# Will this change to a Trainium2 kernel pass its check?

The kernel runs 3 model parts in a row (qwen306, citri, f5) on the 8 cores of one Trainium2 chip. It is written with Tile and Bass and kept as a source tree under src/, which a build step joins into one file. The check builds it, runs it in the instruction-level simulator with the race detector on, and compares the outputs with a reference. The source before the change passes.

## The change

~~~diff
--- a/src/citri/output.py
+++ b/src/citri/output.py
@@ -2,23 +2,18 @@
 from src.common import kit
 from src.citri.config import CT
 from src.common.mm import turn_blocks
-from src.common.order import Section
 from src.qwen306 import late
 ACT = mybir.ActivationFunctionType
-def own_rows(k):
+def own_rows(k, s):
     nc, t, c, ar = k.nc, k.t, k.consts, k.arena
-    with Section(k, "own_rows") as s:
-        k.late.down(s, 0, 5)
-        k.late.down(s, 1, 3)
-        late.rows(k, s, 0, 64, 1)
-        turned = s.pe(turn_blocks(s, ar.bank16(6), [t["y1T"][:, i, :] for i in range(CT)]))
-        k.late.take(s, 0, 5)
-        k.late.take(s, 1, 3)
+    qwen = late.rows(k, s, 0, 64, 1)
+    turned = s.pe(turn_blocks(s, ar.bank16(6), [t["y1T"][:, i, :] for i in range(CT)]))
+    def take():
+        qwen()
         s.act.need(turned)
         m = s.act(nc.scalar.copy(t["y1all"][0:88, 0], ar.bank16(6)[0:88, 0:768]))
-        nc.scalar.preload_act_table(ACT.Exp)
         s.ends_at(m, t["y1all"], ar.psum[3])
-        s.ends_at(turned, t["y1T"], c.ident)
+    return take
 def rows(k):
     y = k.t["y1all"]
     return [(y[lo:hi], y[lo:hi, 0]) for lo, hi in ((0, 64), (72, 88))]
--- a/src/f5/attention.py
+++ b/src/f5/attention.py
@@ -1,6 +1,6 @@
 from concourse import mybir
 from src.common.mm import blocks, chain, cols, turn_blocks
-from src.common.norm import spread_rstd
+from src.common.norm import rstd_diagonal, spread
 from src.common.order import Section
 from src.common.warm import warm
 from src.f5.setup import scale_weights
@@ -11,27 +11,35 @@
     with Section(k, "f5_centre") as s:
         m = s.dve(nc.vector.scalar_tensor_tensor(out=f["hS"][:], in0=ar.bank(2)[:, 0:64].unsqueeze(1).to_broadcast([128, 6, 64]), scalar=-1.0, in1=k.t["y1T"][:, :, 0:64], op0=ALU.mult, op1=ALU.add))
         s.ends_at(m, f["hS"], ar.psum[1], k.t["y1T"])
-def norm(k):
+def norm(k, rows, fill):
     nc, f, ar = k.nc, k.f, k.arena
     with Section(k, "f5_norm") as s:
         k.late.project(s, "up", 2, 4)
         sq = s.act(nc.scalar.activation(f["sq"][:, 0:6, :], f["hS"][:], ACT.Square))
-        wide, m = spread_rstd(k, s, [f["sq"][:, i % 6, :] for i in range(KT)], [sq] * KT, 64, 1.0, EPS, 7, f["rs"], f["dg"])
+        rest = rstd_diagonal(k, s, [f["sq"][:, i % 6, :] for i in range(KT)], [sq] * KT, 64, 1.0, EPS, 7, f["rs"], f["dg"])
+        next(rest)
+        k.late.product(s, 2, 4)
+        take = rows(s)
+        wide, m = spread(k, s, f["dg"], 64, 7, next(rest))
         s.act.need(m)
         m = s.act(nc.scalar.copy(f["rsS"][:], wide))
         s.ends_at(m, f["rsS"], f["sq"], ar.psum[3], f["hS"])
-        k.late.product(s, 2, 4)
+        take()
+        nc.scalar.preload_act_table(ACT.Exp)
+        k.late.down(s, 0, 5)
+        k.late.take(s, 0, 5)
         marks = [s.dve(nc.vector.tensor_scalar(out=f["xb"][:, i, :], in0=k.t["y1T"][:, source(i), 0:64], scalar1=f["mb"][:, i : i + 1], scalar2=None, op0=ALU.add)) for i in range(KT)]
         s.ends_at(marks[-1], f["xb"], f["mb"], k.t["y1T"])
         s.ends_at(s.dve(nc.vector.memset(f["V"][:], 1.0)), f["V"])
         scale_weights(k, s)
+        s.sp.need(m)
+        k.stream.pump(s, fill)
 def qkv(k):
     with Section(k, "f5_qkv") as s:
         project_qkv(k, s)
 def project_qkv(k, s):
     nc, f, c, ar = k.nc, k.f, k.consts, k.arena
     item, loaded = k.stream.use(s, "fqkv")
-    warm(k, s, WARM["gather"], 5)
     s.pe.need(loaded)
     rstd = f["rsA"][:].rearrange("p r t -> p (r t)")
     biased, out = [], []
@@ -46,7 +54,7 @@
     def rope(j):
         s.pe.need(biased[j])
         m = s.pe(nc.tensor.matmul(ar.bank(3 + j), f["turn"][:], f["qb"][:, j, :], start=True, stop=True))
-        warm(k, s, WARM["turn"], 5)
+        k.late.down(s, 1, 7, ((1,), (2, 3))[j])
         s.dve.need(biased[j])
         a = s.dve(nc.vector.tensor_tensor(out=f["t1"][:, j, :], in0=f["qb"][:, j, :], in1=f["cosT"][:], op=ALU.mult))
         s.dve.need(m)
@@ -55,8 +63,8 @@
         out.append(s.dve(nc.vector.tensor_tensor(out=f["qkT"][:, j, :], in0=f["t1"][:, j, :], in1=f["t2"][:, j, :], op=ALU.add)))
     ready = [s.pe(project(j)) for j in range(3)]
     s.sp.need(ready[0])
-    k.stream.pump(s, "fdown1")
-    warm(k, s, WARM["turn"], 5)
+    k.stream.pump(s, "fdown0")
+    k.late.down(s, 1, 7, (0,))
     k.stream.free(s, "fqkv", ready[2])
     s.ends_at(ready[2], f["hA"])
     bias(0, ready[0], 1.0)
@@ -64,6 +72,7 @@
     rope(0)
     rope(1)
     read = bias(2, ready[2], 1.0)
+    k.late.take(s, 1, 7)
     s.ends_at(read, f["rsA"])
     s.ends_at(out[1], *(f[n] for n in ("t1", "t2", "turn", "cosT", "sinT", "qkT")), ar.psum[2])
     s.ends_at(biased[2], f["bias"], f["qn"], f["qb"])
@@ -172,7 +181,6 @@
         return self.out[last]
 def attention(k):
     with Section(k, "f5_attention") as s:
-        done = Columns(k, s).run()
-        s.sp.need(done)
-        k.stream.pump(s, "fdown3")
+        k.stream.pump(s, "fdown1")
+        Columns(k, s).run()
 
--- a/src/f5/config.py
+++ b/src/f5/config.py
@@ -5,7 +5,7 @@
 EPS = 1e-6
 SCALE = 0.125
 PARTS, WIDE = 4, 256
-WARM = {"square": 4, "gather": 8, "turn": 3, "fill": 3, "mix": 12}
+WARM = {"square": 4, "fill": 3, "mix": 12}
 SHIFT_A, SCALE_A, GATE_A, SHIFT_M, SCALE_M, GATE_M = range(6)
 def source(i):
     return i % 6
--- a/src/f5/mlp.py
+++ b/src/f5/mlp.py
@@ -32,6 +32,7 @@
             m = chain(s, cols(bank, i % 2, 64), [(cols(blocks(wo[r // 4][0].t, 4)[:, r % 4, :], i), f["mA"][:, r, :]) for r in range(KT)])
             if i == 0:
                 s.sp.need(s.pe(m))
+                k.stream.pump(s, "fdown3")
         last = s.pe(m)
         s.dve.need(last)
         for i in pair:
--- a/src/f5/plan.py
+++ b/src/f5/plan.py
@@ -63,5 +63,5 @@
     wo = [(f"fwo{j}", 4096, [(cut(4), rows(ins["f5_w_o"][512 * j : 512 * (j + 1), :]))]) for j in range(2)]
     up = [(f"fup{j}", 4096, [(cut(8), rows(ins["f5_w_up"][:, 512 * j : 512 * (j + 1)]))]) for j in range(4)]
     down = [(f"fdown{j}", 4096, [(cut(4), rows(ins["f5_w_down"][512 * j : 512 * (j + 1), :]))]) for j in range(4)]
-    return mod, [qkv, wo[0], up[0], wo[1], *up[1:], *down]
+    return mod, [qkv, *wo, *up, *down]
 
--- a/src/qwen306/late.py
+++ b/src/qwen306/late.py
@@ -40,10 +40,10 @@
         m = s.dve(self.k.nc.vector.scalar_tensor_tensor(out=hid[:, 4 * g : 4 * g + 4, :].rearrange("p k n -> p (k n)"), in0=self.sil(g)[:], scalar=0.5, in1=self.four(bank), op0=ALU.mult, op1=ALU.mult))
         s.ends_at(m, hid, self.sil(g), self.k.arena.psum[bank // 2])
         return m
-    def down(self, s, half, bank):
+    def down(self, s, half, bank, tiles=range(4)):
         k, hid = self.k, self.k.q["hidL"]
         items = [k.stream.use(s, f"down{j}")[0].t for j in range(HT // 4)]
-        for i in range(4):
+        for i in tiles:
             pairs = [(cols(blocks(items[kk // 4], 4)[:, kk % 4, :], 4 * half + i), hid[:, kk, :]) for kk in range(HT)]
             m = chain(s, cols(k.arena.bank(bank), i, N), pairs)
         m = self.mark(s, ("down", half), s.pe(m))
@@ -64,16 +64,18 @@
     s.pe.need(ready)
     wide = k.arena.bank16(bank)
     done = s.pe(turn_blocks(s, wide, [q["y0T"][:, kk, 0:hi] for kk in range(KT)]))
-    s.act.need(done)
-    for i, (c0, c1) in enumerate(PIECES):
-        m = s.act(nc.scalar.copy(q[f"y0all{i}"][lo:hi, 0], wide[lo:hi, c0:c1]))
-        s.ends_at(m, q[f"y0all{i}"])
     s.ends_at(done, q["y0T"], k.consts.ident)
-    s.ends_at(m, k.arena.psum[bank // 2])
+    def take():
+        s.act.need(done)
+        for i, (c0, c1) in enumerate(PIECES):
+            m = s.act(nc.scalar.copy(q[f"y0all{i}"][lo:hi, 0], wide[lo:hi, c0:c1]))
+            s.ends_at(m, q[f"y0all{i}"])
+        s.ends_at(m, k.arena.psum[bank // 2])
+    return take
 def finish(k):
     nc, q = k.nc, k.q
     with Section(k, "qwen_late") as s:
         m = s.dve(nc.vector.tensor_tensor(out=q["y0T"][:, :, EARLY:128], in0=q["xL"][:], in1=q["partRL"][:], op=ALU.add))
         s.ends_at(m, q["xL"], q["partRL"])
-        rows(k, s, 64, 128, 6, m)
+        rows(k, s, 64, 128, 6, m)()
 
--- a/src/schedule.py
+++ b/src/schedule.py
@@ -57,10 +57,9 @@
     mod = (f["mod"][:].rearrange("p (r f) -> p r f", r=8), f["modS"][:], "R p f -> S p R f")
     with exchange(k, t["parts"][:], mod[0], sems=2) as x:
         block(k, 0)
-        k.stream.fill("cdown12")
         sums(k, x)
         x.all_gather(mod, sem=1)
-    gate(k, 0, "fup1")
+    gate(k, 0, "fwo1")
     entry = [(f["hA"][:].rearrange("p r k t -> p r (k t)"), f["hS"][:].rearrange("p k t -> p (k t)"), "R p f -> S p R f"), (f["rsA"][:], f["rsS"][:], "R p f -> S p R f")]
     with exchange(k, t["parts"][:], *(out for out, _, _ in entry), sems=3) as x:
         block(k, 1)
@@ -68,9 +67,8 @@
         gate(k, 1, None, lambda s: setup.prepare(k, s), lambda s, i, ready: setup.mean(k, s, i, ready))
         f5_attention.centre(k)
         x.gather_each(entry[0], sem=1)
-        f5_attention.norm(k)
+        f5_attention.norm(k, lambda s: citri_output.own_rows(k, s), "fup3")
         x.gather_each(entry[1], sem=2, wait=True)
-        citri_output.own_rows(k)
 def f5(k):
     f, q, rows = k.f, k.q, (qwen_output.rows(k, 0, 64), citri_output.rows(k))
     with exchange(k, f["mA"][:], q["partRL"][:], *(out[:, 1:] for move in rows for out, _ in move), sems=5) as x:
~~~

## Review

The diff moves own_rows into f5_attention.norm, splits late.rows into a start and a take, and drops the fill of cdown12 from src/schedule.py. From the hunk in src/schedule.py: in which order do the sections of the exchange around gate, centre, norm and f5 stand, and which fill names do the neighbouring lines request?

~~~text
$ cat -n src/schedule.py | sed -n '28,105p'
28	    k.stream.plan([*qplan.loads(k.ins), *blocks[0], *mod])
29	    k.stream.plan(blocks[1], cplan.PLACES)
30	    k.stream.plan(rest, fplan.PLACES)
31	    k.late = late.Late(k)
32	def run(k):
33	    plans(k)
34	    qwen(k)
35	    citri(k)
36	    f5(k)
37	def qwen(k):
38	    q = k.q
39	    start(k)
40	    k.rank(SP, ACT)
41	    own_x(k)
42	    k.stream.fill("up2")
43	    vectors(k)
44	    with exchange(k, q["mixRB"][:], q["mixRA"][:], sems=2) as x:
45	        Woven(k).run("cup01")
46	        for sem, half in enumerate("BA"):
47	            x.all_to_all([tuple(q[f"mix{side}{half}"][:].rearrange("p r h t -> p r (h t)") for side in "RS")], "R p S f -> S p R f", sem=sem)
48	    k.rank(DVE)
49	    qmlp.own_pass(k)
50	    with exchange(k, q["partR0"][:], q["partR1"][:], k.t["eA"][:], sems=3) as x:
51	        qmlp.partner_pass(k, x)
52	        qmlp.finish(k)
53	        k.stream.fill("cse1")
54	        halo.gather(k, x, 2)
55	def citri(k):
56	    t, f = k.t, k.f
57	    mod = (f["mod"][:].rearrange("p (r f) -> p r f", r=8), f["modS"][:], "R p f -> S p R f")
58	    with exchange(k, t["parts"][:], mod[0], sems=2) as x:
59	        block(k, 0)
60	        k.stream.fill("cdown12")
61	        sums(k, x)
62	        x.all_gather(mod, sem=1)
63	    gate(k, 0, "fup1")
64	    entry = [(f["hA"][:].rearrange("p r k t -> p r (k t)"), f["hS"][:].rearrange("p k t -> p (k t)"), "R p f -> S p R f"), (f["rsA"][:], f["rsS"][:], "R p f -> S p R f")]
65	    with exchange(k, t["parts"][:], *(out for out, _, _ in entry), sems=3) as x:
66	        block(k, 1)
67	        sums(k, x)
68	        gate(k, 1, None, lambda s: setup.prepare(k, s), lambda s, i, ready: setup.mean(k, s, i, ready))
69	        f5_attention.centre(k)
70	        x.gather_each(entry[0], sem=1)
71	        f5_attention.norm(k)
72	        x.gather_each(entry[1], sem=2, wait=True)
73	        citri_output.own_rows(k)
74	def f5(k):
75	    f, q, rows = k.f, k.q, (qwen_output.rows(k, 0, 64), citri_output.rows(k))
76	    with exchange(k, f["mA"][:], q["partRL"][:], *(out[:, 1:] for move in rows for out, _ in move), sems=5) as x:
77	        x.to_zero(*rows, sem=1, after=3)
78	        x.to_partner((q["partRL"][:], q["partSL"][:]), sem=4)
79	        f5_attention.qkv(k)
80	        qwen_output.store(k, "A")
81	        citri_output.store(k)
82	        f5_attention.attention(k)
83	        x.all_to_all([(f["mA"][:], f["mS"][:])], "R p S t -> S p R t")
84	    late.finish(k)
85	    parts, rows = [(f[f"y2all{i}"][:], f[f"y2all{i}"][:, 0]) for i in range(PARTS)], qwen_output.rows(k, 64, 128)
86	    with exchange(k, *(out[:, 1:] for out, _ in (*parts, *rows)), stream="out", sems=PARTS + 1) as x:
87	        x.enter_zero(*(out[:, 1:] for out, _ in (*parts, *rows)))
88	        x.to_zero(rows, sem=PARTS, entered=True)
89	        f5_mlp.mlp(k)
90	        qwen_output.store(k, "B")
91	        x.to_zero(*([part] for part in parts), entered=True)
92	    f5_output.store(k)
~~~

The order is printed: own_rows stands at src/schedule.py line 73, to_partner for partRL and partSL at line 78, ahead of f5_attention.qkv at line 79, where the diff places the down and take of half 1. From the diff's late hunk: which tiles do down, take and project write, and which banks and marks do they leave behind?

~~~text
$ cat -n src/qwen306/late.py | sed -n '1,79p'
1	from concourse import mybir
2	from src.common.mm import blocks, chain, cols, turn_blocks
3	from src.common.order import Section
4	from src.qwen306.config import EARLY, HT, KT, LATE, PIECES
5	ALU, ACT = mybir.AluOpType, mybir.ActivationFunctionType
6	N = 2 * LATE
7	class Late:
8	    def __init__(self, k):
9	        self.k, self.marks = k, {}
10	    def mark(self, s, key, mark):
11	        self.marks[key] = s, mark
12	        return mark
13	    def need(self, s, lane, *keys):
14	        lane.need(*(m for of, m in map(self.marks.get, keys) if of is s))
15	    def four(self, bank):
16	        return self.k.arena.bank(bank)[:, 0 : 4 * N]
17	    def sil(self, g):
18	        return self.k.q[f"silL{g % 2}"]
19	    def project(self, s, name, g, bank):
20	        k, h = self.k, self.k.q["h2L"]
21	        item, loaded = k.stream.use(s, f"{name}{g}")
22	        s.pe.need(loaded)
23	        for i in range(4):
24	            m = chain(s, cols(k.arena.bank(bank), i, N), [(cols(blocks(item.t, KT)[:, kk, :], i), h[:, :, kk, :]) for kk in range(KT)])
25	        m = self.mark(s, (name, g), s.pe(m))
26	        k.stream.free(s, f"{name}{g}", m)
27	        s.ends_at(m, h)
28	        return m
29	    def silu(self, s, g, bank):
30	        nc, sil = self.k.nc, self.sil(g)
31	        self.need(s, s.act, ("gate", g))
32	        m = s.act(nc.scalar.activation(sil[:], self.four(bank), ACT.Tanh, scale=0.5))
33	        s.dve.need(m)
34	        m = self.mark(s, ("silu", g), s.dve(nc.vector.scalar_tensor_tensor(out=sil[:], in0=sil[:], scalar=1.0, in1=self.four(bank), op0=ALU.add, op1=ALU.mult)))
35	        s.ends_at(m, sil, self.k.arena.psum[bank // 2])
36	        return m
37	    def product(self, s, g, bank):
38	        hid = self.k.q["hidL"]
39	        self.need(s, s.dve, ("up", g), ("silu", g))
40	        m = s.dve(self.k.nc.vector.scalar_tensor_tensor(out=hid[:, 4 * g : 4 * g + 4, :].rearrange("p k n -> p (k n)"), in0=self.sil(g)[:], scalar=0.5, in1=self.four(bank), op0=ALU.mult, op1=ALU.mult))
41	        s.ends_at(m, hid, self.sil(g), self.k.arena.psum[bank // 2])
42	        return m
43	    def down(self, s, half, bank):
44	        k, hid = self.k, self.k.q["hidL"]
45	        items = [k.stream.use(s, f"down{j}")[0].t for j in range(HT // 4)]
46	        for i in range(4):
47	            pairs = [(cols(blocks(items[kk // 4], 4)[:, kk % 4, :], 4 * half + i), hid[:, kk, :]) for kk in range(HT)]
48	            m = chain(s, cols(k.arena.bank(bank), i, N), pairs)
49	        m = self.mark(s, ("down", half), s.pe(m))
50	        for j in range(HT // 4):
51	            k.stream.free(s, f"down{j}", m)
52	        s.ends_at(m, hid)
53	    def take(self, s, half, bank):
54	        nc, q, four = self.k.nc, self.k.q, slice(4 * half, 4 * half + 4)
55	        acc = self.four(bank).rearrange("p (k n) -> p k n", k=4)
56	        self.need(s, s.act, ("down", half))
57	        m = s.act(nc.scalar.copy(q["partSL"][:, four, :], acc[:, :, LATE:N]))
58	        s.ends_at(m, q["partSL"])
59	        s.dve.need(m)
60	        m = s.dve(nc.vector.tensor_tensor(out=q["xL"][:, four, :], in0=acc[:, :, 0:LATE], in1=q["xL"][:, four, :], op=ALU.add))
61	        s.ends_at(m, q["xL"], self.k.arena.psum[bank // 2])
62	def rows(k, s, lo, hi, bank, ready=None):
63	    nc, q = k.nc, k.q
64	    s.pe.need(ready)
65	    wide = k.arena.bank16(bank)
66	    done = s.pe(turn_blocks(s, wide, [q["y0T"][:, kk, 0:hi] for kk in range(KT)]))
67	    s.act.need(done)
68	    for i, (c0, c1) in enumerate(PIECES):
69	        m = s.act(nc.scalar.copy(q[f"y0all{i}"][lo:hi, 0], wide[lo:hi, c0:c1]))
70	        s.ends_at(m, q[f"y0all{i}"])
71	    s.ends_at(done, q["y0T"], k.consts.ident)
72	    s.ends_at(m, k.arena.psum[bank // 2])
73	def finish(k):
74	    nc, q = k.nc, k.q
75	    with Section(k, "qwen_late") as s:
76	        m = s.dve(nc.vector.tensor_tensor(out=q["y0T"][:, :, EARLY:128], in0=q["xL"][:], in1=q["partRL"][:], op=ALU.add))
77	        s.ends_at(m, q["xL"], q["partRL"])
78	        rows(k, s, 64, 128, 6, m)
~~~

Late.take writes partSL at src/qwen306/late.py line 57 and xL at line 60, and down frees each down item at line 51 after every part. Open hazards: items freed before later parts read them, to_partner reading partSL too early, bank sharing, and the Act table. Where are stream, Section, exchange, to_partner and ends_at defined across src?

~~~text
$ grep -rnE 'def (use|free|pump|fill|plan|ends_at|to_partner|to_zero|gather_each|need|spread|rstd_diagonal|spread_rstd|bank|bank16|exchange|turn_blocks|chain|preload_act_table|rank|own_rows)\b|^class |fdown|partSL|psum\b.*=' src
src/citri/output.py:8:def own_rows(k):
src/citri/gate.py:8:class Ahead:
src/schedule.py:78:        x.to_partner((q["partRL"][:], q["partSL"][:]), sem=4)
src/qwen306/plan.py:50:    "partSL": (49152, [P, 8, LATE], F32),
src/qwen306/attention.py:15:class Woven:
src/qwen306/late.py:7:class Late:
src/qwen306/late.py:13:    def need(self, s, lane, *keys):
src/qwen306/late.py:57:        m = s.act(nc.scalar.copy(q["partSL"][:, four, :], acc[:, :, LATE:N]))
src/qwen306/late.py:58:        s.ends_at(m, q["partSL"])
src/qwen306/qkv.py:10:class Qkv:
src/common/mm.py:1:def chain(s, acc, pairs, ready=None, first=True, more=False):
src/common/mm.py:11:def turn_blocks(s, bank, sources):
src/common/norm.py:9:def rstd_diagonal(k, s, squares, ready, n, back, eps, bank, rs, diag, idle=0, spare=None):
src/common/norm.py:28:def spread(k, s, diag, n, bank, ready):
src/common/norm.py:34:def spread_rstd(k, s, squares, ready, n, back, eps, bank, rs, diag, idle=0, spare=None):
src/common/kit.py:7:class Kit:
src/common/kit.py:17:    def rank(self, *engines):
src/common/arena.py:8:class Arena:
src/common/arena.py:15:        self.psum = [nc.alloc_psum_tensor(f"pair{i}", [P, 1024], F32) for i in range(4)]
src/common/arena.py:24:    def plan(self, table, prefix, base=WORK):
src/common/arena.py:26:    def bank(self, i):
src/common/arena.py:28:    def bank16(self, i):
src/common/stream.py:4:class Item:
src/common/stream.py:8:class Stream:
src/common/stream.py:13:    def plan(self, loads, elsewhere={}):
src/common/stream.py:25:    def fill(self, last):
src/common/stream.py:28:    def pump(self, s, last, engine=None):
src/common/stream.py:42:    def use(self, s, name):
src/common/stream.py:46:    def free(self, s, name, mark):
src/common/order.py:2:class Mark(NamedTuple):
src/common/order.py:5:class Lane:
src/common/order.py:12:    def need(self, *marks):
src/common/order.py:17:class Section:
src/common/order.py:35:    def ends_at(self, mark, *tensors):
src/common/consts.py:5:class Consts:
src/common/exchange.py:6:def exchange(k, *outs, stream=None, sems=1):
src/common/exchange.py:9:class Group:
src/common/exchange.py:18:    def gather_each(self, *moves, sem=0, wait=False):
src/common/exchange.py:30:    def to_partner(self, *moves, sem=0):
src/common/exchange.py:42:    def to_zero(self, *moves, sem=0, after=None, entered=False):
(50 lines in all)
~~~

Exchange lies in src/common/exchange.py with to_partner at line 30, and Stream in src/common/stream.py; the listed uses of partSL are the write at late.py line 57 with its end at line 58 and the send at schedule.py line 78. From these hits: what does to_partner emit at its place in the program, what do sem, after and entered mean, and where is each send waited for?

~~~text
$ cat -n src/common/exchange.py | sed -n '1,75p'
1	from contextlib import contextmanager
2	from concourse import mybir
3	from concourse.replica_groups import CoreAddress, get_dma_mask_from_physical, logical_to_physical_core_id
4	ALL = [list(range(8))]
5	@contextmanager
6	def exchange(k, *outs, stream=None, sems=1):
7	    with k.tc.collective(replica_groups=ALL, shared_outs=list(outs), sems=sems, stream=stream, alternate_barrier_sems=True) as cc:
8	        yield Group(k, cc)
9	class Group:
10	    def __init__(self, k, cc):
11	        self.k, self.cc = k, cc
12	    def all_to_all(self, pairs, pattern, sem=0):
13	        inc = sum(self.cc.remote_dma_broadcast_einops(out, src, remote_sem=self.cc.sems[sem], rearrange=pattern) for out, src in pairs)
14	        self.cc.wait_inc(self.cc.sems[sem], inc, acquire=[out for out, _ in pairs])
15	    def all_gather(self, *moves, sem=0):
16	        inc = sum(self.cc.remote_dma_broadcast_einops(out, src, remote_sem=self.cc.sems[sem], repeat=pattern) for out, src, pattern in moves)
17	        self.cc.wait_inc(self.cc.sems[sem], inc, acquire=[out for out, _, _ in moves])
18	    def gather_each(self, *moves, sem=0, wait=False):
19	        for got, (out, src, pattern) in zip(self.cc.sems[sem:], moves):
20	            inc = self.cc.remote_dma_broadcast_einops(out, src, remote_sem=got, repeat=pattern)
21	            self.cc.wait_inc(got, inc, acquire=[out], block_collective=wait and out is moves[-1][0])
22	    def arms(self):
23	        for arm in self.k.tc.SwitchCoreId([mybir.EngineType.Pool]):
24	            rank, me = arm.logical % 8, arm.pa.phys
25	            def route(to, frm=me, arm=arm, rank=rank):
26	                phys = logical_to_physical_core_id(arm.logical - rank + to, arm.node_id_4)
27	                at = CoreAddress.from_physical(phys)
28	                return dict(pid=at.pnc, routing_id=at.rid, dma_engine_mask=get_dma_mask_from_physical(frm, phys))
29	            yield arm, rank, route
30	    def to_partner(self, *moves, sem=0):
31	        for _, rank, route in self.arms():
32	            way = route(rank ^ 1)
33	            for got, (out, src) in zip(self.cc.sems[sem:], moves):
34	                self.cc.remote_dma(out, src, remote_sem=got, **way)
35	            inc = way["dma_engine_mask"].bit_count()
36	        for got, (out, _) in zip(self.cc.sems[sem:], moves):
37	            self.cc.wait_inc(got, inc, acquire=[out])
38	    def enter_zero(self, *outs):
39	        for _, rank, _ in self.arms():
40	            if not rank:
41	                self.cc.wait_entry_barrier(synchronizes=list(outs))
42	    def to_zero(self, *moves, sem=0, after=None, entered=False):
43	        for arm, rank, route in self.arms():
44	            if not rank and not entered:
45	                self.cc.wait_entry_barrier(synchronizes=[out[:, 1:] for move in moves for out, _ in move])
46	            for got, move in zip(self.cc.sems[sem:], moves):
47	                if rank:
48	                    way = route(0)
49	                    sent = {} if after is None else dict(local_sem=self.cc.sems[after])
50	                    for out, src in move:
51	                        self.cc.remote_dma(out[:, rank], src, remote_sem=got, **way, **sent)
52	                    if sent:
53	                        self.cc.wait_inc(sent["local_sem"], len(move) * way["dma_engine_mask"].bit_count(), acquire_for_writing=[src for _, src in move], block_collective=True)
54	                else:
55	                    peers = [logical_to_physical_core_id(arm.logical + r, arm.node_id_4) for r in range(1, 8)]
56	                    inc = sum(route(0, frm=p)["dma_engine_mask"].bit_count() for p in peers)
57	                    self.cc.wait_inc(got, inc * len(move), acquire=[out[:, 1:] for out, _ in move])
~~~

The grep placed Stream in src/common/stream.py with plan, fill, pump, use and free at lines 13 to 46, and the diff calls use and free for the down items more than once. What does pump load and wait for, and what does a free leave behind when later parts of the same item are still to be read?

~~~text
$ cat -n src/common/stream.py | sed -n '1,60p'
1	from src.common.arena import BF16, P, RING
2	from src.common.order import Section
3	SEMS = 12
4	class Item:
5	    def __init__(self, name, cols, parts):
6	        self.name, self.cols, self.parts = name, cols, parts
7	        self.at = self.t = self.sem = self.mark = self.section = self.freed = None
8	class Stream:
9	    def __init__(self, kit):
10	        self.kit = kit
11	        self.sems = [kit.tc.alloc_semaphore(f"ring{i}") for i in range(SEMS)]
12	        self.items, self.order, self.issued, self.head = {}, [], 0, 0
13	    def plan(self, loads, elsewhere={}):
14	        for name, cols, parts in loads:
15	            self.items[name] = item = Item(name, cols, parts)
16	            item.at, item.sem = elsewhere.get(name), self.sems[len(self.order) % SEMS]
17	            if item.at is None:
18	                item.at = self.head if self.head + 2 * cols <= RING else 0
19	                self.head = item.at + (2 * cols + 31) // 32 * 32
20	            item.t = self.kit.arena.at(f"w_{name}", [P, cols], BF16, item.at)
21	            self.order.append(item)
22	    def overwritten(self, item):
23	        end = item.at + 2 * item.cols
24	        return [o for o in self.order[: self.order.index(item)] if o.at < end and item.at < o.at + 2 * o.cols]
25	    def fill(self, last):
26	        with Section(self.kit, f"stream_{last}") as s:
27	            self.pump(s, last)
28	    def pump(self, s, last, engine=None):
29	        while self.issued < len(self.order):
30	            item = self.order[self.issued]
31	            self.issued += 1
32	            for before in self.overwritten(item):
33	                assert before.freed, f"{item.name} would overwrite {before.name}, still in use"
34	                if before.freed[0] is s:
35	                    s.sp.need(before.freed[1])
36	            for view, src in item.parts:
37	                item.mark = s.dma(item.sem, view(item.t), src, engine)
38	            item.section = s
39	            s.ends_at(item.mark, item.t)
40	            if item.name == last:
41	                return item
42	    def use(self, s, name):
43	        item = self.items[name]
44	        assert item.section is not None, f"{name} is not loaded yet"
45	        return item, (item.mark if item.section is s else None)
46	    def free(self, s, name, mark):
47	        self.items[name].freed = (s, mark)
48	        s.ends_at(mark, self.items[name].t)
~~~

In src/common/exchange.py to_partner emits its remote_dma at its own place, with a remote semaphore and no local one, so src/schedule.py line 78 reads partSL ahead of the moved take. In src/common/stream.py pump asserts that each overwritten item is freed, and makes the sync engine need its latest free where that was made in the same section. Where does lib define the collective's source release and acquire_for_writing?

~~~text
$ grep -rnE 'acquire_for_writing|block_collective|def remote_dma|def wait_inc|def collective|uninit|unwritten' lib/concourse
(library or docs, not printed)
~~~

The grep's hits in lib include tile.py lines 607 to 644, which name block_collective and acquire_for_writing, so tile.py is the place. The lines of tile.py around these hits are read for a send's source.

~~~text
$ cat -n lib/concourse/tile.py | sed -n '590,669p'
(library or docs, not printed)
~~~

Whether the sent bytes were written is left open. partSL stands at src/qwen306/plan.py line 50, offset 49152. Which other tiles lie near these bytes, and how are the down items loaded?

~~~text
$ cat -n src/qwen306/plan.py | sed -n '5,84p'
5	    **{f"xin{i}": (2048 * i, [P, 1024], BF16) for i in range(8)},
6	    "xT": (66048, [P, 4, 8, 128], BF16),
7	    "ropeA": (20480, [P, 8, 2, 128], BF16),
8	    "ropeB": (24576, [P, 8, 2, 128], BF16),
9	    "cos": (32768, [P, 8, 64], BF16),
10	    "sin": (33792, [P, 8, 64], BF16),
11	    "gain": (35840, [P, 256], BF16),
12	    "ga16": (36352, [P, 8], BF16),
13	    "ga": (36384, [P, 8], F32),
14	    "qk": (36864, [P, 2, 384], BF16),
15	    "t1": (38400, [P, 2, 384], BF16),
16	    "t2": (39936, [P, 2, 384], BF16),
17	    "rop": (41472, [P, 2, 384], BF16),
18	    "junkx0": (43008, [P, 1024], BF16),
19	    "junkx1": (16384, [P, 1024], BF16),
20	    "junk": (28672, [P, 2, 384], BF16),
21	    "stat": (45056, [P, 128], F32),
22	    "qkT": (45568, [P, 3, 1024], BF16),
23	    "V": (30208, [P, 8, 130], BF16),
24	    "mix": (34816, [P, 2, 256], BF16),
25	    "peak": (36416, [P, 16], F32),
26	    "rinv": (36480, [P, 16], F32),
27	    **{f"prob{i}": (4096 * i, [P, 2, 1024], BF16) for i in range(2)},
28	    "probT": (8192, [P, 2, 2048], BF16),
29	    "wsq": (53760, [P, 2048], BF16),
30	    "wsk": (64000, [P, 1024], BF16),
31	    "wsv": (18432, [P, 1024], BF16),
32	    **{f"mix{side}{half}": (at, [P, 8, 2, 64], BF16)
33	       for side, half, at in (("S", "A", 53760), ("S", "B", 55808), ("R", "A", 57856), ("R", "B", 59904))},
34	    "xo": (61952, [P, 1024], BF16),
35	    "xoT": (64000, [P, 8, 128], BF16),
36	    "x2T": (0, [P, 8, 128], F32),
37	    "sqT": (16384, [P, 8, 128], BF16),
38	    "h2T": (18432, [P, 8, 128], BF16),
39	    "hidO": (20480, [P, 12, EARLY], BF16),
40	    "hidP": (4096, [P, 12, EARLY], BF16),
41	    "h2P": (8576, [P, 8, EARLY], BF16),
42	    "h2S": (14720, [P, 8, EARLY], BF16),
43	    **{f"part{side}{i}": (at + 1920 * i, [P, (6, 2)[i], EARLY], F32) for side, at in (("S", 10624), ("R", 70144)) for i in range(2)},
44	    "sil": (36864, [P, 2, 4 * EARLY], F32),
45	    "h2L": (22880, [P, 2, 8, LATE], BF16),
46	    "hidL": (24416, [P, 12, 2 * LATE], BF16),
47	    "silL0": (26720, [P, 8 * LATE], F32),
48	    "silL1": (28256, [P, 8 * LATE], F32),
49	    "xL": (6656, [P, 8, LATE], F32),
50	    "partSL": (49152, [P, 8, LATE], F32),
51	    "partRL": (50688, [P, 8, LATE], F32),
52	    "rb": (30720, [P, 128], F32),
53	    "y0T": (31232, [P, 8, 128], BF16),
54	}
55	IN_RING = {f"y0all{i}": (at, [P, 8, c1 - c0], BF16) for i, (at, (c0, c1)) in enumerate(zip((40960, 47104, 53248), PIECES))}
56	def loads(ins):
57	    def cut(k):
58	        return lambda t: t[:].rearrange("p (k n) -> p k n", k=k)
59	    def rows(w):
60	        return w.rearrange("(k p) n -> p k n", p=P)
61	    out = [(f"w{w}", 8 * n, [(cut(8), ins[f"qwen306_w_{w}"].rearrange("(p k) n -> p k n", k=8))]) for w, _, n in QKV]
62	    for j in range(4):
63	        out.append((f"wo{j}", 4096, [(cut(4), rows(ins["qwen306_w_o"][512 * j : 512 * (j + 1), :]))]))
64	    for j in range(GROUPS):
65	        for w in ("gate", "up"):
66	            out.append((f"{w}{j}", 4096, [(cut(8), rows(ins[f"qwen306_w_{w}"][:, 512 * j : 512 * (j + 1)]))]))
67	    for j in range(GROUPS):
68	        out.append((f"down{j}", 4096, [(cut(4), rows(ins["qwen306_w_down"][512 * j : 512 * (j + 1), :]))]))
69	    return out
~~~

partSL fills work offsets 49152 to 50688, where partRL begins, with other early Qwen tiles such as qkT at 45568 before it; the listing shows no citri or f5 tile. The stream's plan takes cplan.PLACES for the second citri block at src/schedule.py line 29. From the diff's folder src/citri: what does its plan place at these bytes, and at which place does cdown12 stand?

~~~text
$ cat -n src/citri/plan.py | sed -n '1,75p'
1	from src.citri.config import EDGE
2	from src.common.arena import BF16, F32, P, WORK
3	TABLE = {
4	    "dg0": (53760, [P, 30, 128], BF16),
5	    "dg1": (61440, [P, 30, 128], BF16),
6	    "xc0": (4096, [P, 6, 96], BF16),
7	    **{f"y16{g}": (5248 + 576 * g, [P, 3, 96], BF16) for g in range(2)},
8	    "eS": (6400, [P, 2, EDGE], BF16),
9	    "eA": (49152, [P, 12, 2, EDGE], BF16),
10	    "pre0": (8576, [P, 4, 92], F32),
11	    "cen": (10784, [P, 6, 92], F32),
12	    "sq": (35328, [P, 6, 128], BF16),
13	    "pre1": (14112, [P, 4, 92], F32),
14	    "bias": (15616, [P, 12], F32),
15	    "mean": (15680, [P, 92], F32),
16	    "rstd": (10048, [P, 92], F32),
17	    "h": (70080, [P, 6, 94], BF16),
18	    "hid": (71264, [P, 12, 94], BF16),
19	    "yb": (16384, [P, 6, 92], F32),
20	    "x1": (18592, [P, 6, 92], F32),
21	    "lsb": (16064, [P, 2, 6], F32),
22	    "sums": (20800, [P, 12, 2], F32),
23	    "g1": (20896, [P, 6], F32),
24	    "g16": (20928, [P, 6], BF16),
25	    "cx0": (51648, [P, 3, 88], BF16),
26	    "cx1": (52192, [P, 3, 88], BF16),
27	    "cy0": (52736, [P, 3, 88], BF16),
28	    "cy1": (53280, [P, 3, 88], BF16),
29	    "part": (20992, [P, 6], F32),
30	    "parts": (21024, [P, 8, 6], F32),
31	    "pool": (21216, [P, 6], F32),
32	    "pool16": (21248, [P, 6], BF16),
33	    "z16": (21280, [P, 1], BF16),
34	    "gate": (21312, [P, 6], F32),
35	    "lsh": (21344, [P, 2, 6], F32),
36	    "rs": (21408, [P, 1], F32),
37	    "diag": (21440, [P, 92], F32),
38	    "y1T": (21824, [P, 6, 88], BF16),
39	}
40	IN_RING = {"y1all": (114688, [P, 8, 768], BF16)}
41	PLACES = {"cup10": WORK + 36864, "cup11": WORK + 43008, "cup12": 40960, "cdown10": 47104, "cse1": 53248, "cdown11": 114688, "cdown12": 120832}
42	def loads(ins):
43	    def cut(k):
44	        return lambda t: t[:, 0:3072].rearrange("p (k n) -> p k n", k=k)
45	    def rows(w):
46	        return w.rearrange("(k p) n -> p k n", p=P)
47	    def block(b):
48	        for j in range(3):
49	            yield f"cup{b}{j}", 3072, [(cut(6), rows(ins[f"citri_w_up{b}"][:, 512 * j : 512 * (j + 1)]))]
50	        for j in range(3):
51	            yield f"cdown{b}{j}", 3072, [(cut(4), rows(ins[f"citri_w_down{b}"][512 * j : 512 * (j + 1), :]))]
52	        yield f"cse{b}", 1344, [
53	            (lambda t: t[:, 0:576].rearrange("p (k n) -> p k n", k=6), rows(ins[f"citri_w_sq{b}"])),
54	            (lambda t: t[0:96, 576:1344], ins[f"citri_w_ex{b}"][:, :]),
55	        ]
56	    up0, up1, up2, down0, down1, down2, se = block(1)
57	    return list(block(0)), [up0, up1, up2, down0, se, down1, down2]
~~~

src/citri/plan.py line 9 puts eA at 49152, the same offset as partSL, so the bytes of the half not yet written may carry eA's data; y1all overlaps cdown11 and cdown12 at 114688. The fdown items in the ring need the f5 places. From the diff's hunk in src/f5/plan.py: where do PLACES put the fwo, fup and fdown items and the f5 tiles?

~~~text
$ cat -n src/f5/plan.py | sed -n '1,67p'
1	from src.common.arena import BF16, F32, P
2	from src.f5.config import PARTS, WIDE
3	KEPT = {
4	    "turn": (5504, [P, P], BF16),
5	    "cosT": (6144, [P, 512], BF16),
6	    "sinT": (7168, [P, 512], BF16),
7	}
8	TABLE = {
9	    "cnat": (74240, [P, 2, 4, 32], BF16),
10	    "c32": (66048, [32, 2, 512], BF16),
11	    "spread": (68096, [32, P], BF16),
12	    "th": (16128, [P, 8], F32),
13	    "sc16": (16160, [P, 8], BF16),
14	    "modS": (60992, [P, 6], F32),
15	    "mod": (16192, [P, 48], F32),
16	    "mod1": (61024, [P, 16], F32),
17	    "mb": (61088, [P, 16], F32),
18	    "bias": (61152, [P, 3], F32),
19	    "rs": (61184, [P, 1], F32),
20	    "sh16": (61216, [P, 8], BF16),
21	    "wt": (43008, [P, 384], F32),
22	    "xb": (0, [P, 8, 64], F32),
23	    "cen": (2048, [P, 8, 64], F32),
24	    "nrm": (4096, [P, 8, 64], F32),
25	    "sq": (8192, [P, 8, 64], BF16),
26	    "hS": (9216, [P, 6, 64], BF16),
27	    "rsS": (9984, [P, 64], F32),
28	    "rsA": (2048, [P, 8, 64], F32),
29	    "hA": (53824, [P, 8, 6, 64], BF16),
30	    "qn": (36864, [P, 3, 512], F32),
31	    "qb": (16384, [P, 3, 512], BF16),
32	    "t1": (45056, [P, 2, 512], BF16),
33	    "t2": (47104, [P, 2, 512], BF16),
34	    "qkT": (63488, [P, 2, 512], BF16),
35	    "V": (65536, [P, 4, 2, 66], BF16),
36	    "dg": (70912, [P, 64], F32),
37	    "row": (20480, [P, 2, 128], BF16),
38	    "mix": (20992, [P, 2, 128], BF16),
39	    "peak": (21504, [P, 8], BF16),
40	    "rinv": (21536, [P, 8], F32),
41	    "probT": (8192, [P, 2, 1024], BF16),
42	    "mS": (12288, [P, 8, 64], BF16),
43	    "mA": (13312, [P, 8, 64], BF16),
44	    "x2": (17408, [P, 8, 64], F32),
45	    "h2": (61440, [P, 8, 66], BF16),
46	    "bup": (60928, [P, 16], F32),
47	    "hid": (67840, [P, 16, 64], BF16),
48	    "y2T": (69888, [P, 8, 64], BF16),
49	    "x16": (71168, [P, 8, 64], BF16),
50	    **{f"y2all{i}": (36864 + 4096 * i, [64, 8, WIDE], BF16) for i in range(PARTS)},
51	}
52	PLACES = {
53	    "fqkv": 0, "fwo0": 57344, "fup0": 27264, "fwo1": 6144, "fup1": 14336,
54	    "fup2": 73728, "fup3": 81920, "fdown0": 65536, "fdown1": 90112, "fdown2": 98304, "fdown3": 106496,
55	}
56	def loads(ins):
57	    def cut(k, a=0, b=None):
58	        return lambda t: t[:].rearrange("p (k n) -> p k n", k=k)[:, :, a:b]
59	    def rows(w):
60	        return w.rearrange("(k p) n -> p k n", p=P)
61	    mod = [(f"fmod{j}", 3072, [(cut(4), rows(ins["f5_w_mod"][512 * j : 512 * (j + 1), :]))]) for j in range(2)]
62	    qkv = ("fqkv", 3072, [(cut(8, 128 * j, 128 * (j + 1)), rows(ins[f"f5_w_{n}"])) for j, n in enumerate("qkv")])
63	    wo = [(f"fwo{j}", 4096, [(cut(4), rows(ins["f5_w_o"][512 * j : 512 * (j + 1), :]))]) for j in range(2)]
64	    up = [(f"fup{j}", 4096, [(cut(8), rows(ins["f5_w_up"][:, 512 * j : 512 * (j + 1)]))]) for j in range(4)]
65	    down = [(f"fdown{j}", 4096, [(cut(4), rows(ins["f5_w_down"][512 * j : 512 * (j + 1), :]))]) for j in range(4)]
66	    return mod, [qkv, wo[0], up[0], wo[1], *up[1:], *down]
~~~

The stream's plan calls kit.arena.at for each item, and the tables give offsets that several tiles share, so the placing in the arena is looked at next. The grep put it in src/common/arena.py, with plan at line 24. How large is RING, where does WORK begin, and how are overlapping tiles placed?

~~~text
$ cat -n src/common/arena.py | sed -n '1,45p'
1	from concourse import mybir
2	BF16, F32 = mybir.dt.bfloat16, mybir.dt.float32
3	P = 128
4	RING = 126 * 1024
5	KEEP = RING
6	WORK = KEEP + 8192
7	TOTAL = 207 * 1024
8	class Arena:
9	    def __init__(self, nc, stack):
10	        self.nc = nc
11	        self.base = (nc.sbuf_base + 31) // 32 * 32
12	        stack.enter_context(nc.sbuf_tensor("arena", [P, TOTAL], mybir.dt.uint8))
13	        self.placed = {}
14	        self.warm = self.at("warm", [P, 512], BF16, KEEP + 4480)
15	        self.psum = [nc.alloc_psum_tensor(f"pair{i}", [P, 1024], F32) for i in range(4)]
16	    def at(self, name, shape, dtype, offset):
17	        size = 4 if dtype == F32 else 2
18	        for n in shape[1:]:
19	            size *= n
20	        assert offset + size <= TOTAL, (name, offset, size)
21	        t = self.nc.alloc_sbuf_tensor_at(name, list(shape), dtype, offset=self.base + offset)
22	        self.placed[name] = t
23	        return t
24	    def plan(self, table, prefix, base=WORK):
25	        return {n: self.at(f"{prefix}_{n}", shape, dtype, base + off) for n, (off, shape, dtype) in table.items()}
26	    def bank(self, i):
27	        return self.psum[i // 2][:, (i % 2) * 512 : (i % 2 + 1) * 512]
28	    def bank16(self, i):
29	        return self.bank(i).bitcast(BF16)
~~~

Sections release tiles through ends_at, and Late.down now runs ends_at and mark over several parts and over two sections. The grep put Section and Lane in src/common/order.py at lines 5 to 35. What do need and ends_at order across sections?

~~~text
$ cat -n src/common/order.py | sed -n '1,80p'
1	from typing import NamedTuple
2	class Mark(NamedTuple):
3	    lane: object
4	    n: int
5	class Lane:
6	    def __init__(self, engine, sem):
7	        self.engine, self.sem, self.n, self.seen = engine, sem, 0, {}
8	    def __call__(self, inst):
9	        inst.then_inc(self.sem, 1)
10	        self.n += 1
11	        return Mark(self, self.n)
12	    def need(self, *marks):
13	        for m in marks:
14	            if m is not None and self.seen.get(m.lane, 0) < m.n:
15	                self.engine.wait_ge(m.lane.sem, m.n)
16	                self.seen[m.lane] = m.n
17	class Section:
18	    def __init__(self, kit, name):
19	        self.kit, self.name, nc = kit, name, kit.nc
20	        self.pe = Lane(nc.tensor, kit.sems["pe"])
21	        self.act = Lane(nc.scalar, kit.sems["act"])
22	        self.dve = Lane(nc.vector, kit.sems["dve"])
23	        self.pool = Lane(nc.gpsimd, kit.sems["pool"])
24	        self.sp = Lane(nc.sync, kit.sems["sp"])
25	        self.dmas, self.ends, self.done = {}, {}, {}
26	    def __enter__(self):
27	        self.guard = self.kit.tc.tile_critical(name=self.name, done=self.done)
28	        self.guard.__enter__()
29	        return self
30	    def dma(self, sem, out, in_, engine=None):
31	        lane = self.dmas.setdefault(id(sem), Lane(None, sem))
32	        (engine or self.kit.nc.sync).dma_start(out=out, in_=in_).then_inc(sem, 16)
33	        lane.n += 16
34	        return Mark(lane, lane.n)
35	    def ends_at(self, mark, *tensors):
36	        for t in tensors:
37	            self.ends[id(t)] = (t, mark)
38	    def __exit__(self, *exc):
39	        if exc[0] is None:
40	            for t, mark in self.ends.values():
41	                self.done.setdefault((mark.lane.sem, mark.n), []).append(t[:])
42	            for lane in (self.pe, self.act, self.dve, self.pool, self.sp, *self.dmas.values()):
43	                if lane.n:
44	                    self.done.setdefault((lane.sem, lane.n), [])
45	        return self.guard.__exit__(*exc)
~~~

src/common/order.py lines 35 to 45 hand marks to Tile per section; arena.py line 21 places tiles at fixed, possibly shared bytes; f5/plan.py line 54 puts fdown0 at 65536 and fdown1 at 90112. Undecided by those lines: whether Tile rejects a read before a write. The question now: does the early send of partSL decide the outcome?

## Verdict

1. Late half 1 moves from own_rows, ahead of the send, into f5_attention.qkv. src/schedule.py line 78 still sends partSL before qkv at line 79.
2. Before: own_rows at line 73 ran both takes, so late.py line 57 had written all eight blocks of partSL when line 78 read them.
3. Now: norm writes blocks 0 to 3, and take(s, 1, 7) writes blocks 4 to 7 after the send in program order. exchange.py line 34 has no local_sem. A race or a deadlock from this pair is unlikely, but the order is the wrong one.
4. partSL occupies 49152 to 50688 (qwen306/plan.py lines 50 and 51). qkT at 45568 covers 3*1024*2 = 6144 bytes, up to 51712, and eA starts at 49152 (citri/plan.py line 9). The second half therefore likely holds another tensor's bytes when sent: this weighs most and fires as a bad read. If the simulator does not check ownership, wrong values follow through late.finish.
5. Down items: fdown0 at 65536 ends at 73728, below fdown1 at 90112; fdown1 is pumped in attention, after qkv. The down items' own ring offsets were not printed, so this is open, likely harmless.
6. Product then down on hidL inside norm: down has no need of its own, and spread's wait in norm.py was not read. Open, weighed lower. The PSUM banks of qkv are also open.

Forecast: bad read.

## The check

~~~text
tile_stack_qwen306_citri_f5.py: 34 modules, 2100 lines
E   concourse.bass_interp.WorkerFailure: Worker process crashed during simulation: 2 (exit code 1), 3 (exit code 1), 4 (exit code 1), 5 (exit code 1), 7 (exit code 1), 8 (exit code 1)
E   Worker 2 raised RuntimeError: Attempt to read data for sbuf tensor timed_kernel/q_partSL_169 (id: 80) accessed memory that's potentially conflicting with
E     - timed_kernel/c_eA_182 (debug: Some(OpDebugInfo(OpDebugInfoData { op_name: None, tensorizer_id: None, filename: Some("tile_stack_qwen306_citri_f5.py"), lineno: Some(24), bass_funcname: Some("common_arena__Arena.at"), kernel_name: Some("test_tile_stack_qwen306_citri_f5:timed_kernel"), 
E    [len(self.mem_ids) = 214]
E   caused by RuntimeError: in instruction I-9492: OpDebugInfo(OpDebugInfoData { op_name: None, tensorizer_id: None, filename: Some("tile_stack_qwen306_citri_f5.py"), lineno: Some(760), bass_funcname: Some("common_exchange__Group.to_partner"), kernel_name: Some("test_tile_stack_qwen306_citri_f5:timed_kernel"), 
E   (The other workers' errors are in this exception's `raised`, and on stderr.)
1 failed
~~~

## Finding the cause

The run answered that the early send is what fails: to_partner on worker 2 read q_partSL where c_eA had last written. A cure likely places the send after qkv, so the other hazards named open matter next. In the changed src/f5/attention.py, after the product on hidL, what does the tensor engine wait for before down, and which banks does project_qkv use?

~~~text
$ cat -n src/f5/attention.py | sed -n '1,80p'
1	from concourse import mybir
2	from src.common.mm import blocks, chain, cols, turn_blocks
3	from src.common.norm import rstd_diagonal, spread
4	from src.common.order import Section
5	from src.common.warm import warm
6	from src.f5.setup import scale_weights
7	from src.f5.config import EPS, KT, QT, SCALE, WARM, source
8	ALU, ACT = mybir.AluOpType, mybir.ActivationFunctionType
9	def centre(k):
10	    nc, f, ar = k.nc, k.f, k.arena
11	    with Section(k, "f5_centre") as s:
12	        m = s.dve(nc.vector.scalar_tensor_tensor(out=f["hS"][:], in0=ar.bank(2)[:, 0:64].unsqueeze(1).to_broadcast([128, 6, 64]), scalar=-1.0, in1=k.t["y1T"][:, :, 0:64], op0=ALU.mult, op1=ALU.add))
13	        s.ends_at(m, f["hS"], ar.psum[1], k.t["y1T"])
14	def norm(k, rows, fill):
15	    nc, f, ar = k.nc, k.f, k.arena
16	    with Section(k, "f5_norm") as s:
17	        k.late.project(s, "up", 2, 4)
18	        sq = s.act(nc.scalar.activation(f["sq"][:, 0:6, :], f["hS"][:], ACT.Square))
19	        rest = rstd_diagonal(k, s, [f["sq"][:, i % 6, :] for i in range(KT)], [sq] * KT, 64, 1.0, EPS, 7, f["rs"], f["dg"])
20	        next(rest)
21	        k.late.product(s, 2, 4)
22	        take = rows(s)
23	        wide, m = spread(k, s, f["dg"], 64, 7, next(rest))
24	        s.act.need(m)
25	        m = s.act(nc.scalar.copy(f["rsS"][:], wide))
26	        s.ends_at(m, f["rsS"], f["sq"], ar.psum[3], f["hS"])
27	        take()
28	        nc.scalar.preload_act_table(ACT.Exp)
29	        k.late.down(s, 0, 5)
30	        k.late.take(s, 0, 5)
31	        marks = [s.dve(nc.vector.tensor_scalar(out=f["xb"][:, i, :], in0=k.t["y1T"][:, source(i), 0:64], scalar1=f["mb"][:, i : i + 1], scalar2=None, op0=ALU.add)) for i in range(KT)]
32	        s.ends_at(marks[-1], f["xb"], f["mb"], k.t["y1T"])
33	        s.ends_at(s.dve(nc.vector.memset(f["V"][:], 1.0)), f["V"])
34	        scale_weights(k, s)
35	        s.sp.need(m)
36	        k.stream.pump(s, fill)
37	def qkv(k):
38	    with Section(k, "f5_qkv") as s:
39	        project_qkv(k, s)
40	def project_qkv(k, s):
41	    nc, f, c, ar = k.nc, k.f, k.consts, k.arena
42	    item, loaded = k.stream.use(s, "fqkv")
43	    s.pe.need(loaded)
44	    rstd = f["rsA"][:].rearrange("p r t -> p (r t)")
45	    biased, out = [], []
46	    def project(j):
47	        return chain(s, ar.bank(j), [(cols(blocks(item.t, KT)[:, kk, :], j), f["hA"][:, :, kk, :]) for kk in range(6)])
48	    def bias(j, m, scale):
49	        s.dve.need(m)
50	        n = s.dve(nc.vector.tensor_tensor(out=f["qn"][:, j, :], in0=ar.bank(j), in1=rstd, op=ALU.mult))
51	        s.act.need(n)
52	        biased.append(s.act(nc.scalar.activation(f["qb"][:, j, :], f["qn"][:, j, :], ACT.Identity, bias=f["bias"][:, j : j + 1], scale=scale)))
53	        return n
54	    def rope(j):
55	        s.pe.need(biased[j])
56	        m = s.pe(nc.tensor.matmul(ar.bank(3 + j), f["turn"][:], f["qb"][:, j, :], start=True, stop=True))
57	        k.late.down(s, 1, 7, ((1,), (2, 3))[j])
58	        s.dve.need(biased[j])
59	        a = s.dve(nc.vector.tensor_tensor(out=f["t1"][:, j, :], in0=f["qb"][:, j, :], in1=f["cosT"][:], op=ALU.mult))
60	        s.dve.need(m)
61	        b = s.dve(nc.vector.tensor_tensor(out=f["t2"][:, j, :], in0=ar.bank(3 + j), in1=f["sinT"][:], op=ALU.mult))
62	        s.dve.need(a, b)
63	        out.append(s.dve(nc.vector.tensor_tensor(out=f["qkT"][:, j, :], in0=f["t1"][:, j, :], in1=f["t2"][:, j, :], op=ALU.add)))
64	    ready = [s.pe(project(j)) for j in range(3)]
65	    s.sp.need(ready[0])
66	    k.stream.pump(s, "fdown0")
67	    k.late.down(s, 1, 7, (0,))
68	    k.stream.free(s, "fqkv", ready[2])
69	    s.ends_at(ready[2], f["hA"])
70	    bias(0, ready[0], 1.0)
71	    bias(1, ready[1], SCALE)
72	    rope(0)
73	    rope(1)
74	    read = bias(2, ready[2], 1.0)
75	    k.late.take(s, 1, 7)
76	    s.ends_at(read, f["rsA"])
77	    s.ends_at(out[1], *(f[n] for n in ("t1", "t2", "turn", "cosT", "sinT", "qkT")), ar.psum[2])
78	    s.ends_at(biased[2], f["bias"], f["qn"], f["qb"])
79	    s.ends_at(read, ar.psum[0], ar.psum[1])
80	class Columns:
~~~

The diff splits spread_rstd into rstd_diagonal and spread inside norm, and the grep put both in src/common/norm.py at lines 9 and 28. Which engine makes the mark that the second next yields, and does spread make the tensor engine wait for it?

~~~text
$ cat -n src/common/norm.py | sed -n '1,45p'
1	from concourse import mybir
2	from src.common.warm import warm
3	ALU = mybir.AluOpType
4	def mean_over_width(k, s, acc, tiles, ready):
5	    for i, t in enumerate(tiles):
6	        s.pe.need(ready[i * len(ready) // len(tiles)] if ready else None)
7	        m = k.nc.tensor.matmul(acc, k.consts.ones[:], t, start=i == 0, stop=i == len(tiles) - 1)
8	    return s.pe(m)
9	def rstd_diagonal(k, s, squares, ready, n, back, eps, bank, rs, diag, idle=0, spare=None):
10	    nc, c = k.nc, k.consts
11	    sums = k.arena.bank(bank)[0 : squares[0].shape[1], 0:1]
12	    for i, t in enumerate(squares):
13	        s.pe.need(ready[i])
14	        m = nc.tensor.matmul(sums, t, c.ones[:, 0:1], start=i == 0, stop=i == len(squares) - 1)
15	    m = s.pe(m)
16	    s.ends_at(m, c.ones)
17	    s.dve.need(m)
18	    warm(k, s, idle, spare)
19	    m = s.dve(nc.vector.tensor_scalar(out=rs[0:n, :], in0=sums[0:n, :], scalar1=back, scalar2=eps, op0=ALU.mult, op1=ALU.add))
20	    s.pool.need(m)
21	    m = s.pool(nc.gpsimd.tensor_tensor(out=rs[0:n, :], in0=rs[0:n, :], in1=c.minus_half[0:n, :], op=ALU.pow))
22	    s.ends_at(m, c.minus_half)
23	    yield m
24	    s.dve.need(m)
25	    m = s.dve(nc.vector.tensor_scalar(out=diag[0:n, 0:n], in0=c.ident32[0:n, 0:n], scalar1=rs[0:n, :], scalar2=None, op0=ALU.mult))
26	    s.ends_at(m, rs, c.ident32)
27	    yield m
28	def spread(k, s, diag, n, bank, ready):
29	    wide = k.arena.bank(bank)[:, 0:n]
30	    s.pe.need(ready)
31	    m = s.pe(k.nc.tensor.matmul(wide, k.consts.ones32[0:n, :], diag[0:n, 0:n], start=True, stop=True))
32	    s.ends_at(m, diag, k.consts.ones32, k.arena.psum[bank // 2])
33	    return wide, m
34	def spread_rstd(k, s, squares, ready, n, back, eps, bank, rs, diag, idle=0, spare=None):
35	    _, m = rstd_diagonal(k, s, squares, ready, n, back, eps, bank, rs, diag, idle, spare)
36	    return spread(k, s, diag, n, bank, m)
~~~

The send at src/schedule.py line 78 in the old file is the reader that fails. Its surroundings in the changed file decide where it can go. Where do to_partner and qkv now stand, and what follows them in f5?

~~~text
$ cat -n src/schedule.py | sed -n '60,92p'
60	        sums(k, x)
61	        x.all_gather(mod, sem=1)
62	    gate(k, 0, "fwo1")
63	    entry = [(f["hA"][:].rearrange("p r k t -> p r (k t)"), f["hS"][:].rearrange("p k t -> p (k t)"), "R p f -> S p R f"), (f["rsA"][:], f["rsS"][:], "R p f -> S p R f")]
64	    with exchange(k, t["parts"][:], *(out for out, _, _ in entry), sems=3) as x:
65	        block(k, 1)
66	        sums(k, x)
67	        gate(k, 1, None, lambda s: setup.prepare(k, s), lambda s, i, ready: setup.mean(k, s, i, ready))
68	        f5_attention.centre(k)
69	        x.gather_each(entry[0], sem=1)
70	        f5_attention.norm(k, lambda s: citri_output.own_rows(k, s), "fup3")
71	        x.gather_each(entry[1], sem=2, wait=True)
72	def f5(k):
73	    f, q, rows = k.f, k.q, (qwen_output.rows(k, 0, 64), citri_output.rows(k))
74	    with exchange(k, f["mA"][:], q["partRL"][:], *(out[:, 1:] for move in rows for out, _ in move), sems=5) as x:
75	        x.to_zero(*rows, sem=1, after=3)
76	        x.to_partner((q["partRL"][:], q["partSL"][:]), sem=4)
77	        f5_attention.qkv(k)
78	        qwen_output.store(k, "A")
79	        citri_output.store(k)
80	        f5_attention.attention(k)
81	        x.all_to_all([(f["mA"][:], f["mS"][:])], "R p S t -> S p R t")
82	    late.finish(k)
83	    parts, rows = [(f[f"y2all{i}"][:], f[f"y2all{i}"][:, 0]) for i in range(PARTS)], qwen_output.rows(k, 64, 128)
84	    with exchange(k, *(out[:, 1:] for out, _ in (*parts, *rows)), stream="out", sems=PARTS + 1) as x:
85	        x.enter_zero(*(out[:, 1:] for out, _ in (*parts, *rows)))
86	        x.to_zero(rows, sem=PARTS, entered=True)
87	        f5_mlp.mlp(k)
88	        qwen_output.store(k, "B")
89	        x.to_zero(*([part] for part in parts), entered=True)
90	    f5_output.store(k)
~~~

src/common/norm.py line 25 makes the second mark on the vector engine, after product, and spread at line 30 holds the tensor engine for it, so hidL is ordered before down. qkv at src/schedule.py line 77 follows the send at line 76, and its take is at attention.py line 75. The question: does the send after qkv pass the check?

On worker 2 the message names a read of q_partSL in bytes that conflict with c_eA, raised by an instruction from to_partner. partSL and eA both start at work offset 49152 (src/qwen306/plan.py line 50, src/citri/plan.py line 9). Late.take fills blocks 4 to 7 of partSL only for half 1. The change moved that take from own_rows, which ran before the exchange, to project_qkv (src/f5/attention.py line 75). The send at src/schedule.py line 76 stayed ahead of f5_attention.qkv at line 77, so in program order it comes after the write of half 0 in norm and before the write of half 1. The second half then still holds what eA had left. The moved take(s, 1, 7) set this off; the patch puts the send after qkv.

~~~diff
--- a/src/schedule.py
+++ b/src/schedule.py
@@ -73,8 +73,8 @@
     f, q, rows = k.f, k.q, (qwen_output.rows(k, 0, 64), citri_output.rows(k))
     with exchange(k, f["mA"][:], q["partRL"][:], *(out[:, 1:] for move in rows for out, _ in move), sems=5) as x:
         x.to_zero(*rows, sem=1, after=3)
+        f5_attention.qkv(k)
         x.to_partner((q["partRL"][:], q["partSL"][:]), sem=4)
-        f5_attention.qkv(k)
         qwen_output.store(k, "A")
         citri_output.store(k)
         f5_attention.attention(k)
~~~

The check likely passes: the send then follows both writes of partSL, and late.finish, which reads partRL, still comes after it. The remaining risk is the Pool order around the later send, or another hazard that the early failure had hidden.

~~~text
tile_stack_qwen306_citri_f5.py: 34 modules, 2100 lines
Relative error of output 0 in the simulator: 3.097e-03
Relative error of output 1 in the simulator: 3.607e-03
Relative error of output 2 in the simulator: 4.467e-03
1 passed
~~~

The fix was run again with one part left out at a time (lines of the changed kernel):
- src/schedule.py:76: needed; without it: E   concourse.bass_interp.WorkerFailure: Worker process crashed during simulation: 1 (exit code 1), 2 (exit code 1), 3 (exit code 1), 4 (exit code 1), 5 (exit code 1), 6 (exit code 1), 7 (exit code 1)
- src/schedule.py:77: needed; without it: E   concourse.bass_interp.WorkerRaceCondition: Worker process crashed during simulation: 1 (exit code 1), 2 (exit code 1), 3 (exit code 1), 4 (exit code 1), 5 (exit code 1), 6 (exit code 1), 7 (exit c

## Why

The change moved the take of half 1, which writes blocks 4 to 7 of partSL, from own_rows into f5_attention.qkv, while to_partner in src/schedule.py stayed ahead of qkv. The send therefore stood before that write in program order. partSL and eA both start at work offset 49152, and worker 2 failed in to_partner on a read of q_partSL potentially conflicting with c_eA. Swapping the two lines, so that qkv precedes to_partner, was the whole patch, and the check passed. The message names the tile but not the half; that the unwritten blocks were those of half 1 comes from the source order.

In the source before the change and in the version that passed, both takes of partSL stood ahead of to_partner; in the change as first checked, which failed, the take of half 1 stood after it.

Read before the verdict: src/schedule.py:28-105, src/qwen306/late.py:1-79, src/common/exchange.py:1-75, src/common/stream.py:1-60, lib/concourse/tile.py:590-669, src/qwen306/plan.py:5-84, src/citri/plan.py:1-75, src/f5/plan.py:1-67, src/common/arena.py:1-45, src/common/order.py:1-80.
